# Will this change to a Trainium2 kernel pass its check?

The kernel runs 3 model parts in a row (loftr, citri, dsdec) on the 8 cores of one Trainium2 chip. It is written with Tile and Bass and kept as a source tree under src/, which a build step joins into one file. The check builds it, runs it in the instruction-level simulator with the race detector on, and compares the outputs with a reference. The source before the change passes.

## The change

~~~diff
--- a/src/dsdec/cache.py
+++ b/src/dsdec/cache.py
@@ -10,18 +10,20 @@
     top = min(b + 4, SEQS)
     return ([k["rot"][:, j, 128 * m:128 * m + 128] for j in range(b, top) for m in range(2)],
             k["rotT"][:, b:top, :, :].rearrange("p j m e -> p (j m e)"))
+def turn(k, s, i, bank, *last):
+    sources, ps = blocks(k, i)[0], k.bank16(bank)
+    wait(k.nc.tensor, *last)
+    for n, source in enumerate(sources):
+        m = k.nc.tensor.transpose(ps[:, 128 * n:128 * n + 128], source, k["ident"][:, :])
+    return s.pe(m)
+def take(k, s, i, engine, bank, *ready):
+    sources, out = blocks(k, i)
+    ps = k.bank16(bank)[:, 0:128 * len(sources)]
+    wait(k.nc.scalar if engine == "act" else k.nc.vector, *ready)
+    return s.act(k.nc.scalar.copy(out, ps)) if engine == "act" else s.dve(k.nc.vector.tensor_copy(out, ps))
 def piece(k, s, i, engine, last=(), bank=None):
-    nc, (sources, out) = k.nc, blocks(k, i)
-    ps = k.bank16(BANK[engine] if bank is None else bank)[:, 0:128 * len(sources)]
-    wait(nc.tensor, *last)
-    for n, source in enumerate(sources):
-        m = nc.tensor.transpose(ps[:, 128 * n:128 * n + 128], source, k["ident"][:, :])
-    m = s.pe(m)
-    if engine == "act":
-        wait(nc.scalar, m)
-        return (s.act(nc.scalar.copy(out, ps)),)
-    wait(nc.vector, m)
-    return (s.dve(nc.vector.tensor_copy(out, ps)),)
+    bank = BANK[engine] if bank is None else bank
+    return (take(k, s, i, engine, bank, turn(k, s, i, bank, *last)),)
 def keys_up(k, s):
     nc = k.nc
     turned = [k.bank16(bank)[:, 0:512] for bank in KEYS]
--- a/src/dsdec/run.py
+++ b/src/dsdec/run.py
@@ -3,6 +3,7 @@
 from src.common.names import ACT
 from src.common.sync import Section
 from src.dsdec import absorb, cache, context, ffn, fresh, merge, project, scores
+ROTATIONS = (12, 2), (13, 4)
 LATS = " ".join(f"lat{b}" for b in range(6))
 def turn_behind_norm(k):
     with Section(k, "cache_b", pe="lat1 lat2 lat3 ident ones b3 b4 b5 b6 b7", act="latT b4 b7", dve="latT b5 b6") as s:
@@ -28,8 +29,8 @@
         gate = pool.run(k, s, lambda: next(spare)())
         absorb.run(k, s, *project.run(k, s, finish.kept(k, s, gate)))
 def wait_for_queries(k):
-    with Section(k, "dsdec_wait", pe="ident ones xsel xT_lo xT_hi yg lat4 lat5 rot b0 b1 b3 b5 b6 b7", act="latT rotT b0 b6",
-                 dve="xdT xsel xs y48s gls yg latT rotT b1 b2 b3 b4 b7") as s:
+    with Section(k, "dsdec_wait", pe="ident ones xsel xT_lo xT_hi yg lat4 lat5 rot b0 b1 b2 b3 b4 b6 b7", act="latT b0 b6",
+                 dve="xdT xsel xs y48s gls yg latT b1 b2 b3 b4 b7") as s:
         last = {"act": (), "dve": ()}
         def piece(i, engine):
             last[engine] = cache.piece(k, s, i, engine, last[engine], 6 if engine == "act" else 7)
@@ -38,22 +39,23 @@
             s.early((engine, s.count[engine]), "y1")
         piece(10, "act")
         merge.residual(k, s)
-        warm.spin(k, 2, bank=5)
-        for i, engine in ((11, "dve"), (12, "act"), (13, "dve")):
-            piece(i, engine)
-            warm.spin(k, 1, bank=5)
+        piece(11, "dve")
+        for i, bank in ROTATIONS:
+            cache.turn(k, s, i, bank)
+        warm.spin(k, 2, bank=1)
 def score(k):
-    with Section(k, "dsdec_score", pe="ones q32 qd latT rotT new newT rotn rotnT ident b0 b1 b2 b3",
-                 act="land_q land_k junk q32 qd p small b2", pool="small half",
-                 dve="land_q land_k q32 small turns kc ks rotn g_c new newT rotnT dots owner spread b1 b2 b3") as s:
+    with Section(k, "dsdec_score", pe="ones q32 qd latT rotT new newT rotn rotnT ident b0 b1 b3 b5",
+                 act="land_q land_k junk q32 qd p small rotT b4 b5", pool="small half",
+                 dve="land_q land_k q32 small turns kc ks rotn g_c new newT rotnT rotT dots owner spread b1 b2 b3 b5") as s:
         ready = scores.operands(k, s)
+        turned = [cache.take(k, s, i, engine, bank) for (i, bank), engine in zip(ROTATIONS, ("dve", "act"))]
         new = fresh.normed(k, s)
         dense = scores.dense(k, s)
         warm.spin(k, 2, bank=0)
-        scores.past(k, s, 0, ready[0])
-        turned = fresh.turned(k, s, *new)
-        past = scores.past(k, s, 1, ready[1])
-        scores.softmax(k, s, past, scores.new(k, s, dense, turned))
+        for t in range(2):
+            scores.past(k, t, ready[t])
+        past = scores.rotations(k, s, *turned)
+        scores.softmax(k, s, past, scores.new(k, s, dense, fresh.turned(k, s, *new)))
         warm.spin(k, 5, bank=0)
 def attend(k):
     with Section(k, "dsdec_context", pe=f"p spread spreadT p32 new ctx ident {LATS} b0 b4 b5 b6",
--- a/src/dsdec/scores.py
+++ b/src/dsdec/scores.py
@@ -2,7 +2,7 @@
 from src.common.names import ACT, ALU, AX
 from src.common.sync import wait
 from src.dsdec.config import LATC, OWN_HEADS, PARTS, ROT, ROWS, SCALE, SEQS
-PAST, NEW = 2, 3
+PAST, NEW = 5, 3
 def operands(k, s):
     land = landed(k).rearrange("p x c (i t) -> p t c i x", t=2)
     q32 = k["q32"][:, :, :, :].rearrange("p c (i t) x -> p t c i x", t=2)
@@ -16,16 +16,21 @@
     return s.act(k.nc.scalar.copy(k["qd"][:, :, :].rearrange("p c (j x) -> p c j x", x=16), landed(k).rearrange("p x c j -> p c j x")))
 def landed(k):
     return k["land_q"][:, :, :].rearrange("p r (h c j) -> p (r h) c j", h=OWN_HEADS, c=PARTS)
-def past(k, s, t, ready):
-    nc, out = k.nc, k.bank(PAST)[0:ROWS, :]
-    parity = out.rearrange("x (m e p) -> x m e p", m=2, e=2)
-    wait(nc.tensor, ready)
-    for c in range(PARTS + 1):
+def past(k, t, ready):
+    wait(k.nc.tensor, ready)
+    for c in range(LATC):
         for g in range(SEQS // 2):
-            j, rows = 2 * g + t, slice(32 * g, 32 * g + 32)
-            to, cache = (out[rows, :], k["latT"][:, j, c, :]) if c < LATC else (parity[rows, :, c - LATC, :], k["rotT"][:, j, :, :])
-            m = nc.tensor.matmul(to, k["q32"][:, c, j, :], cache, start=t + c == 0, stop=t == 1 and c >= LATC,
-                                 skip_group_check=True)
+            j = 2 * g + t
+            k.nc.tensor.matmul(k.bank(PAST)[32 * g:32 * g + 32, :], k["q32"][:, c, j, :], k["latT"][:, j, c, :],
+                               start=t + c == 0, stop=False, skip_group_check=True)
+def rotations(k, s, *ready):
+    wait(k.nc.tensor, *ready)
+    for t in range(2):
+        for e in range(2):
+            for g in range(SEQS // 2):
+                out = k.bank(PAST)[32 * g:32 * g + 32, :].rearrange("x (m e p) -> x m e p", m=2, e=2)[:, :, e, :]
+                m = k.nc.tensor.matmul(out, k["q32"][:, LATC + e, 2 * g + t, :], k["rotT"][:, 2 * g + t, :, :], start=False,
+                                       stop=t == 1, skip_group_check=True)
     return s.pe(m)
 def new(k, s, *ready):
     nc, new = k.nc, k.bank(NEW)[0:ROWS, 0:SEQS]
--- a/src/outputs.py
+++ b/src/outputs.py
@@ -14,8 +14,8 @@
 def send_y1(k, sem):
     rows_to_first(k, sem, [(lambda r, odd=odd: k.rows1[r, odd::2, :], k["y1"][64 - 64 * odd:128 - 64 * odd, :]) for odd in range(2)],
                   [k.rows1])
-def store_y1(k):
-    for q in range(4):
+def store_y1(k, quarters):
+    for q in quarters:
         store(k, k.outs[1][256 * q:256 * q + 256, :], k.rows1[2 * q:2 * q + 2])
 def store_y2(k):
     out = k.outs[2][:, :].rearrange("t (r h c) -> h t r c", r=8, h=2)
--- a/src/schedule.py
+++ b/src/schedule.py
@@ -63,12 +63,13 @@
     outputs.send_y0(k, 4)
     k.stream.run("stream_query", dsdec_load.early(k))
     citri.hidden(k)
-    gather(k, 1, k["land_ysum"][:, :], k["msg_ysum"][:, :], "R p f -> S (R p) f")
     from_first(k, 3, k["land_kept"][:, :], lambda r: k["y48s"][:, r, :])
+    gather(k, 5, k["y48"][:, :, :], k["land_kept"][:, :])
+    gather(k, 1, k["land_ysum"][:, :], k["msg_ysum"][:, :], "R p f -> S (R p) f", last=True)
     dsdec.fill(k, "hT1", "sqT", "q32", "p32", "xs")
-    gather(k, 5, k["y48"][:, :, :], k["land_kept"][:, :], last=True)
     k.stream.pause("msg_ysum", "land_kept")
     k.stream.run("stream_cache", dsdec_load.later(k))
+    outputs.store_y0(k, 0)
 def last_layer(k):
     dsdec.beside_sums(k)
     dsdec.query(k)
@@ -83,20 +84,18 @@
     dsdec.score(k)
     dsdec.attend(k)
     scatter(k, 2, k["land_c"][:, :, :], k["msg_c"][:, :, :])
-    k.stream.pause("msg_c")
-    outputs.store_y0(k, 0)
     dsdec.values(k)
     gather(k, 3, k["land_m"][:, :, :], flat(k, "mixTd"))
-    k.stream.pause("mixTd")
-    outputs.store_y0(k, 1)
     dsdec.out(k)
     gather(k, 4, k["land_x"][:, :, :], k["x2s16"][:, :])
     k.stream.pause("x2s16")
     k.stream.run("stream_last", dsdec_load.last(k))
+    outputs.store_y0(k, 1)
+    outputs.store_y1(k, range(0, 2))
     dsdec.ffn_up(k)
     gather(k, 5, k["land_h"][:, :, :], flat(k, "hidTd"))
     k.stream.pause("hidTd")
-    outputs.store_y1(k)
+    outputs.store_y1(k, range(2, 4))
     dsdec.ffn_down(k)
     gather(k, 6, k["land_y"][:, :, :], k["ys"][:, :], last=True)
     outputs.store_y2(k)
~~~

## Review

The change keeps the rotation transposes in dsdec_wait but moves their copies into dsdec_score, moves the past scores to PSUM bank 5 and moves output stores. What do the sections of src/dsdec/run.py declare and run before the change?

~~~text
$ cat -n src/dsdec/run.py | sed -n '1,80p'
1	from src.citri import finish, pool
2	from src.common import warm
3	from src.common.names import ACT
4	from src.common.sync import Section
5	from src.dsdec import absorb, cache, context, ffn, fresh, merge, project, scores
6	LATS = " ".join(f"lat{b}" for b in range(6))
7	def turn_behind_norm(k):
8	    with Section(k, "cache_b", pe="lat1 lat2 lat3 ident ones b3 b4 b5 b6 b7", act="latT b4 b7", dve="latT b5 b6") as s:
9	        for i, engine, bank in ((3, "dve", 6), (4, "act", 7), (5, "dve", 5), (6, "act", 4)):
10	            cache.piece(k, s, i, engine, (), bank)
11	        warm.spin(k, 1, bank=3)
12	def beside_sums(k):
13	    with Section(k, "beside_sums", pe="ident lat3 b1 " + k.rest.touches(20), dve="latT b1") as s:
14	        cache.piece(k, s, 7, "dve", (), 1)
15	        s.pe(k.rest.steps(20)[0])
16	def fill(k, *names):
17	    with Section(k, "fill_" + names[0], pool=" ".join(names)) as s:
18	        absorb.fill(k, s, *names)
19	def query(k):
20	    with Section(k, "dsdec_query",
21	                 pe="land_ysum sel w_sq mean16 squeezed w_ex sqT ones ident hT1 w_qd0 w_qd1 w_kv qn ukT qnT qr "
22	                    "w_uk b0 b1 b3 b5 b6 b7 " + k.rest.touches(12),
23	                 act="vecs2 squeezed gate xdT sqT qnT msg_q ukT b0 b3 b5 b6",
24	                 dve="vecs2 mean16 gate half_ls gls y48 x48 xdT hT1 small qn kvs turns qc qs qr msg_q b0 b1 b3 b5 b7",
25	                 pool="small half") as s:
26	        spare = iter((lambda: k.rest.steps(3), lambda: k.rest.steps(3),
27	                      lambda: (cache.keys_up(k, s), k.rest.steps(6), warm.spin(k, 5, bank=6))))
28	        gate = pool.run(k, s, lambda: next(spare)())
29	        absorb.run(k, s, *project.run(k, s, finish.kept(k, s, gate)))
30	def wait_for_queries(k):
31	    with Section(k, "dsdec_wait", pe="ident ones xsel xT_lo xT_hi yg lat4 lat5 rot b0 b1 b3 b5 b6 b7", act="latT rotT b0 b6",
32	                 dve="xdT xsel xs y48s gls yg latT rotT b1 b2 b3 b4 b7") as s:
33	        last = {"act": (), "dve": ()}
34	        def piece(i, engine):
35	            last[engine] = cache.piece(k, s, i, engine, last[engine], 6 if engine == "act" else 7)
36	        finish.own(k, s, lambda: (piece(8, "act"), piece(9, "dve")))
37	        for engine in ("act", "dve"):
38	            s.early((engine, s.count[engine]), "y1")
39	        piece(10, "act")
40	        merge.residual(k, s)
41	        warm.spin(k, 2, bank=5)
42	        for i, engine in ((11, "dve"), (12, "act"), (13, "dve")):
43	            piece(i, engine)
44	            warm.spin(k, 1, bank=5)
45	def score(k):
46	    with Section(k, "dsdec_score", pe="ones q32 qd latT rotT new newT rotn rotnT ident b0 b1 b2 b3",
47	                 act="land_q land_k junk q32 qd p small b2", pool="small half",
48	                 dve="land_q land_k q32 small turns kc ks rotn g_c new newT rotnT dots owner spread b1 b2 b3") as s:
49	        ready = scores.operands(k, s)
50	        new = fresh.normed(k, s)
51	        dense = scores.dense(k, s)
52	        warm.spin(k, 2, bank=0)
53	        scores.past(k, s, 0, ready[0])
54	        turned = fresh.turned(k, s, *new)
55	        past = scores.past(k, s, 1, ready[1])
56	        scores.softmax(k, s, past, scores.new(k, s, dense, turned))
57	        warm.spin(k, 5, bank=0)
58	def attend(k):
59	    with Section(k, "dsdec_context", pe=f"p spread spreadT p32 new ctx ident {LATS} b0 b4 b5 b6",
60	                 act="spreadT primed half b5", dve="p32 ctx small msg_c b0 b4 b6") as s:
61	        context.run(k, s)
62	        warm.prime(k, s, ACT.Silu)
63	def values(k):
64	    with Section(k, "dsdec_values", pe="ones land_c w_uv b1 b7", dve="mixTd b1") as s:
65	        warm.spin(k, 11)
66	        merge.values(k, s)
67	def out(k):
68	    with Section(k, "dsdec_out", pe="ones land_m w_od b2 b7", dve="xs x2s x2s16 b2") as s:
69	        warm.spin(k, 13)
70	        s.early(merge.project(k, s), "x2s16")
71	def ffn_up(k):
72	    with Section(k, "dsdec_up", pe="ones ident land_x h2Td w_gate0 w_gate1 w_upd0 w_upd1 fold small hidd b2 b3 b4 b5 b6 b7",
73	                 act="land_x junk small gated b5", pool="small half",
74	                 dve="vecs2 h2Td small gated hidd hidTd b2 b3 b4 b5 b6") as s:
75	        warm.spin(k, 14)
76	        ffn.up(k, s)
77	def ffn_down(k):
78	    with Section(k, "dsdec_down", pe="ones land_h w_downd b1 b7", dve="ys x2s b1") as s:
79	        warm.spin(k, 13)
80	        ffn.down(k, s)
~~~

Lines 30 to 44 showed dsdec_wait declaring b2 and b4 for dve while its pe list lacked them, and the change now lets pe write banks 2 and 4 through turn with no wait arguments. How does Section turn these lists into orders, and what do wait and early do?

~~~text
$ cat -n src/common/sync.py | sed -n '1,80p'
1	ENGINES = ("pe", "act", "dve", "pool")
2	def lines(tc):
3	    return {e: tc.alloc_semaphore(f"line_{e}") for e in ENGINES}
4	class Section:
5	    def __init__(self, k, name, **uses):
6	        self.k, self.uses, self.done = k, uses, {}
7	        self.count, self.marks = dict.fromkeys(ENGINES, 0), 0
8	        self.guard = k.tc.tile_critical(name=name, done=self.done)
9	    def __enter__(self):
10	        self.guard.__enter__()
11	        return self
12	    def __exit__(self, *error):
13	        if error[0] is None:
14	            for e, names in self.uses.items():
15	                assert self.count[e], f"{e} has no mark"
16	                self.early((self.k.lines[e], self.count[e]), names)
17	            assert all(e in self.uses for e in ENGINES if self.count[e]), "an engine's tensors are not listed"
18	        return self.guard.__exit__(*error)
19	    def early(self, mark, names):
20	        mark = (self.k.lines.get(mark[0], mark[0]), mark[1]) if isinstance(mark[0], str) else mark
21	        self.done.setdefault(mark, []).extend(self.k[n][:] for n in names.split())
22	    def _mark(self, engine, inst):
23	        self.marks += 1
24	        inst.then_inc(self.k.lines[engine], self.marks - self.count[engine])
25	        self.count[engine] = self.marks
26	        return self.k.lines[engine], self.marks
27	    def pe(self, inst):
28	        return self._mark("pe", inst)
29	    def act(self, inst):
30	        return self._mark("act", inst)
31	    def dve(self, inst):
32	        return self._mark("dve", inst)
33	    def pool(self, inst):
34	        return self._mark("pool", inst)
35	def wait(engine, *marks):
36	    for sem, count in marks:
37	        engine.wait_ge(sem, count)
~~~

src/common/sync.py lines 12 to 26 showed that each engine's listed tensors are released at that engine's last mark, with line counters set by a running mark number. Which banks does merge.residual write on pe and read on dve, and with which waits?

~~~text
$ cat -n src/dsdec/merge.py | sed -n '1,70p'
1	from concourse import bass
2	from src.common.matmul import chain
3	from src.common.names import ALU
4	from src.common.sync import wait
5	from src.dsdec.config import CHUNKS, LATC, OWN_HEADS, PAD, PART, TOKENS
6	MIX, OUT, TURN = 1, 2, 1
7	def residual(k, s):
8	    nc, v, ps = k.nc, k.nc.vector, k.bank16(TURN)
9	    wait(nc.tensor, s.dve(v.tensor_copy(k["xsel"][:, :, :], k["xdT"][:, bass.ds((k.rank % 4) * 2, 2), :])))
10	    for half in range(2):
11	        m = nc.tensor.transpose(ps[PAD * half:PAD * half + TOKENS, 0:128], k["xsel"][:, half, :], k["ident"][:, :])
12	    wait(v, s.pe(m))
13	    for half in range(2):
14	        rows = slice(PAD * half, PAD * half + TOKENS)
15	        s.dve(v.tensor_copy(k["xs"][rows, :], ps[rows, 0:128]))
16	def values(k, s):
17	    nc = k.nc
18	    out = k.bank(MIX)[:, 0:OWN_HEADS * TOKENS].rearrange("p (h t) -> p h t", h=OWN_HEADS)
19	    land = k["land_c"][:, :, :].rearrange("p r (h c j) -> p h c r j", h=OWN_HEADS, c=LATC)
20	    for h in range(OWN_HEADS):
21	        m = chain(k, out[:, h, :], [(k["w_uv"][:, c, h, :], land[:, h, c]) for c in range(LATC)], shared=True)
22	    wait(nc.vector, s.pe(m))
23	    s.dve(nc.vector.tensor_copy(k["mixTd"][:, :, 0:TOKENS], out))
24	def project(k, s):
25	    nc, v = k.nc, k.nc.vector
26	    out = k.bank(OUT)[:, 0:PART]
27	    for i in range(CHUNKS):
28	        r, h = i // OWN_HEADS, i % OWN_HEADS
29	        for half in range(2):
30	            m = nc.tensor.matmul(out[PAD * half:PAD * half + PAD, :], k["land_m"][:, r, PAD * h:PAD * h + PAD],
31	                                 k["w_od"][:, i, PART * half:PART * half + PART], start=i == 0, stop=i == CHUNKS - 1,
32	                                 skip_group_check=True)
33	    wait(v, s.pe(m))
34	    m = s.dve(v.tensor_tensor(k["x2s16"][:, :], out, k["xs"][:, :], ALU.add))
35	    s.dve(v.tensor_tensor(k["x2s"][:, :], out, k["xs"][:, :], ALU.add))
36	    return m
~~~

Which banks does finish.own, called at src/dsdec/run.py line 36, use, and on which waits do its matmuls stand?

~~~text
$ cat -n src/citri/finish.py | sed -n '1,80p'
1	from src.citri.config import CHUNKS, HALF, HALO, KEPT, ROWS
2	from src.citri.mlp import REST
3	from src.common.names import ALU
4	from src.common.sync import wait
5	OWN = (0, 3)
6	def gain(k, chunks, columns):
7	    return k["gls"][:, chunks].unsqueeze(2).to_broadcast([128, chunks.stop - chunks.start, columns])
8	def kept(k, s, *ready):
9	    v, marks = k.nc.vector, []
10	    wait(v, *ready)
11	    for half in range(2):
12	        part = slice(HALF * half, HALF * half + HALF)
13	        m = s.dve(v.tensor_tensor(k["xdT"][:, part, :], k["y48"][:, part, :], gain(k, part, KEPT), ALU.mult))
14	        wait(v, m)
15	        marks.append(s.dve(v.tensor_tensor(k["xdT"][:, part, :], k["xdT"][:, part, :], k["x48"][:, :, :], ALU.add)))
16	    return marks
17	def own(k, s, meanwhile):
18	    nc, v, marks = k.nc, k.nc.vector, []
19	    whole, yg = slice(0, CHUNKS), k["yg"]
20	    s.dve(v.tensor_tensor(yg[:, :, 0:KEPT], k["y48s"][:, :, :], gain(k, whole, KEPT), ALU.mult))
21	    for half in range(2):
22	        part = slice(HALF * half, HALF * half + HALF)
23	        y = k.bank(REST[half])[:, 0:HALF * (ROWS - KEPT)].rearrange("p (q t) -> p q t", q=HALF)
24	        marks.append(s.dve(v.tensor_tensor(yg[:, part, KEPT:], y, gain(k, part, ROWS - KEPT), ALU.mult)))
25	    one = k["ident"][:, :]
26	    for half, bank in enumerate(OWN):
27	        out = k.bank(bank)
28	        for q in range(HALF):
29	            cols, x = slice(128 * q, 128 * q + 128), k["xT_hi" if q > 1 else "xT_lo"][:, q % 2, :]
30	            for lo, at in ((0, HALO + 1), (ROWS // 2, HALO)):
31	                nc.tensor.matmul(out[lo:lo + ROWS // 2, cols], x[:, at:at + ROWS - 1:2], one, start=q == 0, stop=False,
32	                                 skip_group_check=True)
33	    meanwhile()
34	    for half, bank in enumerate(OWN):
35	        out = k.bank(bank)
36	        wait(nc.tensor, marks[half])
37	        for q in range(HALF):
38	            m = nc.tensor.matmul(out[:, 128 * q:128 * q + 128], yg[:, HALF * half + q, :], one, start=False, stop=True,
39	                                 skip_group_check=True)
40	        m, cols = s.pe(m), slice(512 * half, 512 * half + 512)
41	        wait(nc.scalar if half == 0 else v, m)
42	        if half == 0:
43	            s.act(nc.scalar.copy(k["y1"][:, cols], out))
44	        else:
45	            s.dve(v.tensor_copy(k["y1"][:, cols], out))
~~~

src/dsdec/merge.py lines 8 to 15 showed residual transposing into bank 1 and dve copying xs out of it, with pe not waiting for those copies; src/citri/finish.py lines 24 and 36 showed pe waiting for the dve reads of REST banks. What does warm.spin write in its bank, and does it wait?

~~~text
$ cat -n src/common/warm.py | sed -n '1,50p'
1	def spin(k, count, bank=7):
2	    one = k["ones"][:, 0:1]
3	    for _ in range(count):
4	        k.nc.tensor.matmul(k.bank(bank), one.to_broadcast([128, 128]), one.to_broadcast([128, 512]), start=True, stop=True)
5	def prime(k, s, func):
6	    return s.act(k.nc.scalar.activation(k["primed"][:, :], k["half"][:, :], func))
~~~

The printed finish.py lines did not settle which bank numbers REST names. Where over src/ are banks placed and named, including the k.bank and k.bank16 definitions, REST and BANK?

~~~text
$ grep -rnE 'def bank|REST\b|KEYS\b|BANK\b|psum|bank16\(|k\.bank\(' src
src/citri/pool.py:6:BANK = 0
src/citri/pool.py:9:    mean, sq, ex = (k.bank(BANK)[:, at:at + n] for at, n in ((0, CHUNKS), (CHUNKS, 1), (CHUNKS + 1, CHUNKS)))
src/citri/mlp.py:7:FIRST, SUMS, REST = 6, 7, (2, 4)
src/citri/mlp.py:17:        out = k.bank(bank)
src/citri/mlp.py:36:    nc, v, ps = k.nc, k.nc.vector, k.bank16(SUMS)[0:CHUNKS, 0:128]
src/citri/mlp.py:37:    out = k.bank(FIRST)[:, 0:CHUNKS * (KEPT + 1)].rearrange("p (c t) -> p c t", c=CHUNKS)
src/citri/mlp.py:59:            names |= {f"w_down{i // 4}", f"b{REST[half]}"} | ({"pick", "bias2"} if i == 0 else set())
src/citri/mlp.py:64:            out = k.bank(REST[half])[:, 0:4 * (ROWS - KEPT)].rearrange("p (q t) -> p q t", q=4)
src/citri/conv.py:10:    nc, out = k.nc, k.bank(BANKS[c // 2])[:, 256 * (c % 2):256 * (c % 2) + 256]
src/citri/conv.py:16:    root = norms.statistics(k, s, [k.bank(b) for b in BANKS], k["cstats"], stat[:, 0:2], EPS, [(low,), (high,)])
src/citri/conv.py:20:    a = norms.centre(k, s, rows[0], k.bank(BANKS[0]), stat)
src/citri/conv.py:22:    b = s.act(nc.scalar.activation(rows[1], k.bank(BANKS[1]), ACT.Identity, bias=stat[:, 2:3], scale=stat[:, 1:2]))
src/citri/conv.py:27:        ps = k.bank(bank).rearrange("p (c t) -> p c t", c=4)
src/citri/finish.py:2:from src.citri.mlp import REST
src/citri/finish.py:23:        y = k.bank(REST[half])[:, 0:HALF * (ROWS - KEPT)].rearrange("p (q t) -> p q t", q=HALF)
src/citri/finish.py:27:        out = k.bank(bank)
src/citri/finish.py:35:        out = k.bank(bank)
src/common/warm.py:4:        k.nc.tensor.matmul(k.bank(bank), one.to_broadcast([128, 128]), one.to_broadcast([128, 512]), start=True, stop=True)
src/common/arena.py:59:        self.banks = [nc.alloc_psum_tensor(f"bank{i}", [128, 512], F32) for i in range(BANKS)]
src/common/vectors.py:64:    nc, turned = k.nc, k.bank16(bank)
src/common/kernel.py:14:    def bank(self, i):
src/common/kernel.py:17:    def bank16(self, i):
src/loftr/mix.py:11:            m = nc.tensor.matmul(k.bank(DEN)[0:rows, 8 * n + 2 * c:8 * n + 2 * c + 2], k["qT"][:, c, first:first + rows],
src/loftr/mix.py:16:        marks[t] = s.dve(v.tensor_scalar(k["inv"][0:rows, n, :], k.bank(DEN)[0:rows, 8 * n:8 * n + 8], 1e-6, None, ALU.add))
src/loftr/mix.py:26:            m = nc.tensor.matmul(k.bank(banks[c // 2])[0:rows, 130 * (c % 2):130 * (c % 2) + 130], k["qT"][:, c, first:first + rows],
src/loftr/mix.py:32:            num = k.bank(banks[half])[0:rows, 0:260].rearrange("p (h n) -> p h n", n=HEAD + 1)[:, :, 0:HEAD]
src/loftr/mix.py:40:        ps = k.bank16(bank)[:, 0:2 * TOKENS].rearrange("p (c t) -> p c t", c=2)
src/loftr/handover.py:8:    ps = k.bank16(BANKS[half])[:, 0:512].rearrange("p (c t) -> p c t", c=2)
src/loftr/query.py:10:    out = [k.bank(b)[:, 0:2 * TOKENS].rearrange("p (c t) -> p c t", c=2) for b in (2, 3)]
src/loftr/norm_in.py:13:    views = [k.bank16(bank)[:, 0:2 * TOKENS].rearrange("p (c t) -> p c t", c=2) for bank in banks]
src/loftr/mlp.py:13:        out = k.bank(UP[i // 2])[:, 0:2 * TOKENS].rearrange("p (c t) -> p c t", c=2)
src/loftr/mlp.py:26:        add_bias(k, k.bank(bank)[0:rows, 0:256], "loftr_b_mdown", rows=rows, cols=slice(256 * half, 256 * half + 256))
src/loftr/mlp.py:29:    out, cols = k.bank(DOWN[t, half])[0:rows, 0:256], slice(256 * half, 256 * half + 256)
src/loftr/state.py:5:BANK = 4
src/loftr/state.py:8:    out = k.bank(BANK)[:, 0:LAND]
src/loftr/attn_out.py:12:        out = k.bank(BANKS[t])[0:rows, :]
src/loftr/attn_out.py:18:        out = k.bank(BANKS[t])[0:rows, :]
src/loftr/attn_out.py:24:    a, b = norm_in.normed(k, s, k.bank(BANKS["a"]), k.bank(BANKS["b"])[0:SIDE, :], k["x2na"][:, :], k["x2nb"][0:SIDE, :],
src/loftr/attn_out.py:33:        m = s.act(nc.scalar.copy(k["x2" + t][0:rows, :], k.bank(BANKS[t])[0:rows, :]))
src/loftr/keys.py:9:    return [(k.bank(BANKS[what])[TAIL * c:TAIL * c + TAIL, 0:128], slice(128 * c, 128 * c + 128)) for c in range(CHUNKS)]
(74 lines in all)
~~~

src/common/warm.py lines 1 to 4 showed spin writing all of its bank with no wait, so spin in bank 1 stands against the dve reads in merge.py line 15; mlp.py line 7 gives REST as 2 and 4. Where do the docs describe what the race detector reports?

~~~text
$ grep -rnE '[Rr]ace|detector' docs
(library or docs, not printed)
~~~

On race reports the library may decide more exactly. Where in lib/concourse is the detector implemented or stubbed?

~~~text
$ grep -rnE 'race_detect|RaceDetect|data race|vector_clock|happens.before' lib/concourse
(library or docs, not printed)
~~~

The searches pointed to lib/concourse/race_detector.pyi; no exemption for spins has been shown. Does cache.piece make pe wait for anything later than the earlier piece's copy, which would cover the dve reads of bank 1?

~~~text
$ cat -n src/dsdec/cache.py | sed -n '1,50p'
1	from src.common.sync import wait
2	from src.dsdec.config import LATC, OWN_HEADS, PASTC, SEQS
3	BANK, KEYS = {"dve": 6, "act": 7}, (3, 5)
4	PIECES = [(b, c) for b in range(SEQS) for c in range(0, LATC, 2)] + [(0, LATC), (4, LATC)]
5	def blocks(k, i):
6	    b, c = PIECES[i]
7	    if c < LATC:
8	        at = [(n, 128 * (c + x)) for x in range(2) for n in range(PASTC)]
9	        return [k[f"lat{b}"][:, n, lo:lo + 128] for n, lo in at], k["latT"][:, b, c:c + 2, :].rearrange("p x e -> p (x e)")
10	    top = min(b + 4, SEQS)
11	    return ([k["rot"][:, j, 128 * m:128 * m + 128] for j in range(b, top) for m in range(2)],
12	            k["rotT"][:, b:top, :, :].rearrange("p j m e -> p (j m e)"))
13	def piece(k, s, i, engine, last=(), bank=None):
14	    nc, (sources, out) = k.nc, blocks(k, i)
15	    ps = k.bank16(BANK[engine] if bank is None else bank)[:, 0:128 * len(sources)]
16	    wait(nc.tensor, *last)
17	    for n, source in enumerate(sources):
18	        m = nc.tensor.transpose(ps[:, 128 * n:128 * n + 128], source, k["ident"][:, :])
19	    m = s.pe(m)
20	    if engine == "act":
21	        wait(nc.scalar, m)
22	        return (s.act(nc.scalar.copy(out, ps)),)
23	    wait(nc.vector, m)
24	    return (s.dve(nc.vector.tensor_copy(out, ps)),)
25	def keys_up(k, s):
26	    nc = k.nc
27	    turned = [k.bank16(bank)[:, 0:512] for bank in KEYS]
28	    for h in range(OWN_HEADS):
29	        for c in range(LATC):
30	            m = nc.tensor.transpose(turned[h][:, 128 * c:128 * c + 128], k["w_uk"][:, c, h, :], k["ident"][:, :])
31	    wait(nc.scalar, s.pe(m))
32	    for h in range(OWN_HEADS):
33	        s.act(nc.scalar.copy(k["ukT"][:, h, :], turned[h]))
~~~

src/dsdec/cache.py line 16 waits for last, which src/dsdec/run.py lines 33 to 35 set to an earlier copy, so no cover for bank 1 is shown. Where does docs/trainium-docs/programming-models/02-tile.md describe critical sections, the tile_critical of src/common/sync.py line 8, and whether Tile orders instructions inside one?

~~~text
$ grep -rnE 'tile_critical.*(inside|order|sync|wait|done)|Critical sections' docs/trainium-docs/programming-models/02-tile.md
(library or docs, not printed)
~~~

What does lib/concourse/race_detector.pyi record for accesses and semaphores, and does it leave out PSUM or overwritten matmul results?

~~~text
$ cat -n lib/concourse/race_detector.pyi | sed -n '1,80p'
(library or docs, not printed)
~~~

Those lines of lib/concourse/race_detector.pyi printed no exemption for PSUM, and its lines 44 to 49 count as a PsumBankConflict, among other cases, unordered accesses of two engines to the same bank and the same quadrant of 32 partitions; 02-tile.md line 118 says that Tile puts no waits between the instructions of a section's body. Bank 1 stays uncovered. Does the run of the changed kernel report it?

## Verdict

1. The change moves rotation transposes into banks 2 and 4, their copies into dsdec_score, past scores to bank 5, output stores to other places (store_y0(k, 1) later, the other moved ones earlier), and the warm-up matmuls of dsdec_wait from bank 5 to bank 1.
2. Banks 2 and 4: dve reads REST banks 2 and 4 in src/citri/finish.py line 24, and pe waits for those marks in line 36 before turn. This part is closed. Section entry waits for the copies out of banks 2 and 4 are likely, but stay open.
3. Bank 1: src/dsdec/merge.py lines 8 to 15 transpose into bank 1, then dve copies xs out of it. Before, spin used bank 5. Now spin writes all of bank 1 (src/common/warm.py line 4) without a wait. After residual, pe waits in piece 11 for piece 9's copy alone, a mark older than the xs copies; both turn calls have no wait. Tile adds none between the instructions of a section's body.
4. The spin in bank 1 is therefore unordered with the dve reads of bank 1: a PSUM conflict between pe and dve, which weighs most and fires as a data race.

Forecast: data race.

## The check

~~~text
tile_stack_loftr_citri_dsdec.py: 49 modules, 1789 lines
E   concourse.bass_interp.WorkerRaceCondition: Worker process crashed during simulation: 1 (exit code 1), 2 (exit code 1), 3 (exit code 1), 4 (exit code 1), 5 (exit code 1), 7 (exit code 1), 8 (exit code 1)
E   Worker 1 raised bass_rust.PsumBankConflict: PSUM bank conflict (core 0): PE WRITE(bank1) and the earlier DVE READ(bank1) both use PSUM bank 1, partitions 0-31, and nothing orders them: the earlier instruction is DVE instruction #144 and engine PE is only synchronized with DVE instructions through #143. Two engines may not access one 2048-byte PSUM bank within the same 32-partition quadrant at the same time, reads included and whether or not their bytes overlap (here partitions 0-47 on DVE and 0-127 on PE): the bank is one single-ported RAM per partition and the hardware does not arbitrate. On trn2 the NEFF runs to completion and NRT reports TRAINIUM_NC_ERROR_TYPE_PSUM_COLLISION (NRT_EXEC_COMPLETED_WITH_ERR, code 1004), a colliding read can return corrupted data and a colliding Activation or DVE write is mostly dropped; measured for every pairing of a PE write, an Activation read or write and a DVE read or write in one block, clean across quadrants and across banks. Order the two with a semaphore wait, or put them on different banks. (neuron-cc's scheduler fences such pairs, in a 
E   Prior Instruction I-4650 : DVE TensorCopy out=[dt.bfloat16@timed_kernel/xs_236_set:[[128, 48], [1, 128]]] in=[dt.bfloat16@bank1_set:[[1024, 48], [1, 128]]]  update:S[line_dve]+=2 layer=timed_kernel
E   Current Instruction I-4675 :  PE Matmult out=[dt.float32@bank1_set:[[512, 128], [1, 512]]] in=[dt.bfloat16@timed_kernel/ones_102_set:[[2, 128], [0, 512]], dt.bfloat16@timed_kernel/ones_102_set:[[2, 128], [0, 128]]] start_tensor_calc=True stop_tensor_calc=True tile_size=(128, 128) tile_position=(0, 0)  layer=timed_kernel
E   Prior READ AP: PhysicalAccessPattern(ap=[[1024, 48], [1, 128]], offset=0, dtype=dt.bfloat16, dynamic_ap_info=None, memref='bank1', memsetref='bank1_set', shape_register=None, bass_ap=None)
E   Current WRITE AP: PhysicalAccessPattern(ap=[[512, 128], [1, 512]], offset=0, dtype=dt.float32, dynamic_ap_info=None, memref='bank1', memsetref='bank1_set', shape_register=None, bass_ap=None)
E   Prior Instruction Traceback:
E     File "test_sim_stack_loftr_citri_dsdec.py", line 1161, in test_tile_stack_loftr_citri_dsdec
E       _rtest()
E     File "test_sim_stack_loftr_citri_dsdec.py", line 867, in test_tile_stack_loftr_citri_dsdec
E       _ret = tile_stack_loftr_citri_dsdec_kernel(tc, ins, outs)
E     File "src/main.py:18, in tile_stack_loftr_citri_dsdec_kernel
E       schedule__run(common_kernel__Kernel(tc, ins, outs, schedule__slots(), schedule__ORDER))
E     File "src/schedule.py:45, in schedule__run
E       schedule__last_layer(k)
E     File "src/schedule.py:78, in schedule__last_layer
E       dsdec_run__wait_for_queries(k)
E     File "src/dsdec/run.py:41, in dsdec_run__wait_for_queries
E       dsdec_merge__residual(k, s)
E     File "src/dsdec/merge.py:15, in dsdec_merge__residual
E       s.dve(v.tensor_copy(k["xs"][rows, :], ps[rows, 0:128]))
E   Current Instruction Traceback:
E     File "test_sim_stack_loftr_citri_dsdec.py", line 1161, in test_tile_stack_loftr_citri_dsdec
E       _rtest()
E     File "test_sim_stack_loftr_citri_dsdec.py", line 867, in test_tile_stack_loftr_citri_dsdec
E       _ret = tile_stack_loftr_citri_dsdec_kernel(tc, ins, outs)
E     File "src/main.py:18, in tile_stack_loftr_citri_dsdec_kernel
E       schedule__run(common_kernel__Kernel(tc, ins, outs, schedule__slots(), schedule__ORDER))
E     File "src/schedule.py:45, in schedule__run
E       schedule__last_layer(k)
E     File "src/schedule.py:78, in schedule__last_layer
E       dsdec_run__wait_for_queries(k)
E     File "src/dsdec/run.py:45, in dsdec_run__wait_for_queries
E       common_warm__spin(k, 2, bank=1)
E     File "src/common/warm.py:4, in common_warm__spin
E       k.nc.tensor.matmul(k.bank(bank), one.to_broadcast([128, 128]), one.to_broadcast([128, 512]), start=True, stop=True)
E   (The other workers' errors are in this exception's `raised`, and on stderr.)
1 failed
~~~

## Finding the cause

The run reported the PE write of src/dsdec/run.py line 45 against the DVE copy of src/dsdec/merge.py line 15 in bank 1, as weighed. Which exact lines do dsdec_wait and dsdec_score hold now, and is bank 5 absent from the act and dve lists of dsdec_wait?

~~~text
$ cat -n src/dsdec/run.py | sed -n '18,64p'
18	    with Section(k, "fill_" + names[0], pool=" ".join(names)) as s:
19	        absorb.fill(k, s, *names)
20	def query(k):
21	    with Section(k, "dsdec_query",
22	                 pe="land_ysum sel w_sq mean16 squeezed w_ex sqT ones ident hT1 w_qd0 w_qd1 w_kv qn ukT qnT qr "
23	                    "w_uk b0 b1 b3 b5 b6 b7 " + k.rest.touches(12),
24	                 act="vecs2 squeezed gate xdT sqT qnT msg_q ukT b0 b3 b5 b6",
25	                 dve="vecs2 mean16 gate half_ls gls y48 x48 xdT hT1 small qn kvs turns qc qs qr msg_q b0 b1 b3 b5 b7",
26	                 pool="small half") as s:
27	        spare = iter((lambda: k.rest.steps(3), lambda: k.rest.steps(3),
28	                      lambda: (cache.keys_up(k, s), k.rest.steps(6), warm.spin(k, 5, bank=6))))
29	        gate = pool.run(k, s, lambda: next(spare)())
30	        absorb.run(k, s, *project.run(k, s, finish.kept(k, s, gate)))
31	def wait_for_queries(k):
32	    with Section(k, "dsdec_wait", pe="ident ones xsel xT_lo xT_hi yg lat4 lat5 rot b0 b1 b2 b3 b4 b6 b7", act="latT b0 b6",
33	                 dve="xdT xsel xs y48s gls yg latT b1 b2 b3 b4 b7") as s:
34	        last = {"act": (), "dve": ()}
35	        def piece(i, engine):
36	            last[engine] = cache.piece(k, s, i, engine, last[engine], 6 if engine == "act" else 7)
37	        finish.own(k, s, lambda: (piece(8, "act"), piece(9, "dve")))
38	        for engine in ("act", "dve"):
39	            s.early((engine, s.count[engine]), "y1")
40	        piece(10, "act")
41	        merge.residual(k, s)
42	        piece(11, "dve")
43	        for i, bank in ROTATIONS:
44	            cache.turn(k, s, i, bank)
45	        warm.spin(k, 2, bank=1)
46	def score(k):
47	    with Section(k, "dsdec_score", pe="ones q32 qd latT rotT new newT rotn rotnT ident b0 b1 b3 b5",
48	                 act="land_q land_k junk q32 qd p small rotT b4 b5", pool="small half",
49	                 dve="land_q land_k q32 small turns kc ks rotn g_c new newT rotnT rotT dots owner spread b1 b2 b3 b5") as s:
50	        ready = scores.operands(k, s)
51	        turned = [cache.take(k, s, i, engine, bank) for (i, bank), engine in zip(ROTATIONS, ("dve", "act"))]
52	        new = fresh.normed(k, s)
53	        dense = scores.dense(k, s)
54	        warm.spin(k, 2, bank=0)
55	        for t in range(2):
56	            scores.past(k, t, ready[t])
57	        past = scores.rotations(k, s, *turned)
58	        scores.softmax(k, s, past, scores.new(k, s, dense, fresh.turned(k, s, *new)))
59	        warm.spin(k, 5, bank=0)
60	def attend(k):
61	    with Section(k, "dsdec_context", pe=f"p spread spreadT p32 new ctx ident {LATS} b0 b4 b5 b6",
62	                 act="spreadT primed half b5", dve="p32 ctx small msg_c b0 b4 b6") as s:
63	        context.run(k, s)
64	        warm.prime(k, s, ACT.Silu)
~~~

What does docs/trainium-docs/programming-models/02-tile.md say from line 116 on about which accesses a section waits for at entry?

~~~text
$ cat -n docs/trainium-docs/programming-models/02-tile.md | sed -n '116,165p'
(library or docs, not printed)
~~~

The lines of src/dsdec/run.py showed bank 5 absent from the act and dve lists of dsdec_wait. Does the check pass when the two warm-up matmuls go back to bank 5 and pe lists b5 again?

The message names a PSUM bank conflict: the PE matmult of warm.spin (src/common/warm.py line 4, issued at src/dsdec/run.py line 45) writes bank 1 while nothing orders it after the DVE copy of src/dsdec/merge.py line 15, DVE instruction 144, which reads bank 1 into xs. PE is synchronized with DVE through instruction 143 and no further. In dsdec_wait, residual lets DVE copy xs after the PE transposes; PE then runs piece 11, whose wait is on piece 9's copy, and the two turn calls without waits, and reaches spin. The change set this off by moving the warm-up from bank 5 to bank 1.

~~~diff
--- a/src/dsdec/run.py
+++ b/src/dsdec/run.py
@@ -29,7 +29,7 @@
         gate = pool.run(k, s, lambda: next(spare)())
         absorb.run(k, s, *project.run(k, s, finish.kept(k, s, gate)))
 def wait_for_queries(k):
-    with Section(k, "dsdec_wait", pe="ident ones xsel xT_lo xT_hi yg lat4 lat5 rot b0 b1 b2 b3 b4 b6 b7", act="latT b0 b6",
+    with Section(k, "dsdec_wait", pe="ident ones xsel xT_lo xT_hi yg lat4 lat5 rot b0 b1 b2 b3 b4 b5 b6 b7", act="latT b0 b6",
                  dve="xdT xsel xs y48s gls yg latT b1 b2 b3 b4 b7") as s:
         last = {"act": (), "dve": ()}
         def piece(i, engine):
@@ -42,7 +42,7 @@
         piece(11, "dve")
         for i, bank in ROTATIONS:
             cache.turn(k, s, i, bank)
-        warm.spin(k, 2, bank=1)
+        warm.spin(k, 2, bank=5)
 def score(k):
     with Section(k, "dsdec_score", pe="ones q32 qd latT rotT new newT rotn rotnT ident b0 b1 b3 b5",
                  act="land_q land_k junk q32 qd p small rotT b4 b5", pool="small half",
~~~

The conflict in bank 1 should disappear, since the warm-up then writes bank 5, which no act or dve line of dsdec_wait lists. The kernel likely passes, with the later rotation copies, the bank 5 scores and the moved stores kept.

~~~text
tile_stack_loftr_citri_dsdec.py: 49 modules, 1789 lines
Relative error of output 0 in the simulator: 2.714e-03
Relative error of output 1 in the simulator: 3.267e-03
Relative error of output 2 in the simulator: 4.619e-03
1 passed
~~~

The fix was run again with one part left out at a time (lines of the changed kernel):
- src/dsdec/run.py:32: not needed, the check passes without it.
- src/dsdec/run.py:45: needed, the last part left.

What is left of the fix, which passes:

~~~diff
--- a/src/dsdec/run.py
+++ b/src/dsdec/run.py
@@ -42,7 +42,7 @@
         piece(11, "dve")
         for i, bank in ROTATIONS:
             cache.turn(k, s, i, bank)
-        warm.spin(k, 2, bank=1)
+        warm.spin(k, 2, bank=5)
 def score(k):
     with Section(k, "dsdec_score", pe="ones q32 qd latT rotT new newT rotn rotnT ident b0 b1 b3 b5",
                  act="land_q land_k junk q32 qd p small rotT b4 b5", pool="small half",
~~~

## Why

In dsdec_wait, merge.residual transposes into bank 1 on PE, and DVE then copies bank 1 into xs (src/dsdec/merge.py line 15). The change moved warm.spin from bank 5 to bank 1, at src/dsdec/run.py line 45. After residual, the section's code gives PE one wait before spin, in piece 11, for piece 9's earlier copy; both turn calls pass no marks. Worker 1 raised PsumBankConflict: nothing ordered the PE write of bank 1 after DVE instruction 144, PE being synchronized with DVE only through 143. Putting spin back on bank 5 alone made the check pass; listing b5 for pe was not needed.

In these runs, the closing warm-up matmuls of dsdec_wait held in bank 5, absent from that section's act and dve lists, and failed in bank 1, where no wait ordered them after DVE's xs copies.

Read before the verdict: src/dsdec/run.py:1-80, src/common/sync.py:1-80, src/dsdec/merge.py:1-70, src/citri/finish.py:1-80, src/common/warm.py:1-50, src/dsdec/cache.py:1-50, lib/concourse/race_detector.pyi:1-80.
